# Will this change to a Trainium2 kernel pass its check?

The kernel runs 3 model parts in a row (lintf, moonenc, read2) on the 8 cores of one Trainium2 chip. It is written with Tile and Bass and kept as a source tree under src/, which a build step joins into one file. The check builds it, runs it in the instruction-level simulator with the race detector on, and compares the outputs with a reference. The source before the change passes.

## The change

~~~diff
--- a/src/common/arena.py
+++ b/src/common/arena.py
@@ -13,11 +13,11 @@
     return out
 LINTF_FRONT = rows(
     55296,
-    *((f"x{i}", [128, 1024], BF) for i in range(6)),
+    *((f"x{g}", [128, 2, 1024], BF) for g in range(3)),
     *((f"hn{i}", [128, 1024], BF) for i in range(6)),
     ("hT", [128, 8, 768], BF),
     ("wq", [128, 8, 128], BF), ("wk", [128, 8, 128], BF), ("wv", [128, 8, 128], BF),
-    ("qT", [128, 768], BF), ("kT", [128, 768], BF), ("vaug", [128, 6, 2, 65], BF),
+    ("qz", [128, 2, 768], BF), ("kT", [128, 768], BF), ("vaug", [128, 6, 2, 65], BF),
     ("sT0", [128, 1408], BF), ("sT1", [128, 1408], BF),
     ("elu", [128, 2, 256], F32),
     ("mixn", [128, 6, 128], BF), ("mixT", [128, 768], BF),
@@ -44,7 +44,7 @@
     161792,
     ("m_n", [96, 416], BF), ("m_hT", [104, 4, 96], BF), ("m_hT_all", [104, 4, 768], BF),
     ("m_qk", [128, 6, 2, 52], BF), ("m_rot", [128, 8, 3, 2, 16], F32),
-    ("m_qkT", [52, 2, 768], BF), ("m_vaug", [128, 6, 53], BF), ("m_negm", [128, 6], BF), ("m_inv", [128, 6], F32),
+    ("m_qkT", [128, 2, 768], BF), ("m_vaug", [128, 6, 53], BF), ("m_negm", [128, 6], BF), ("m_inv", [128, 6], F32),
     ("r_gm", [128, 576], BF), ("r_go", [128, 576], BF),
 )
 MOON_LATE = rows(
--- a/src/common/consts.py
+++ b/src/common/consts.py
@@ -11,9 +11,10 @@
         p.affine_select(ident[:], ident[:], [[-1, 128]], ALU.not_equal, 1.0, base=0, channel_multiplier=1).then_inc(s, 1)
         p.affine_select(mask[:, 0:3:2, :], mask[:, 0:3:2, :], [[0, 2], [1, 128]], ALU.is_ge, 0.0, base=0, channel_multiplier=-1).then_inc(s, 1)
 def moon(e):
-    s = e.sem("const")
-    with e.tc.tile_critical(name="ones", done={(s, 2): [e.sb("m_vaug")[:], e.sb("m_h2T")[:]]}):
-        e.pool.memset(e.sb("m_vaug")[:, :, 52:53], 1.0).then_inc(s, 1)
-        e.pool.wait_ge(s, 1)
-        e.pool.memset(e.sb("m_h2T")[96:105, :, :], 1.0).then_inc(s, 1)
+    s, p = e.sem("const"), e.pool
+    with e.tc.tile_critical(name="ones", done={(s, 3): [e.sb("m_vaug")[:], e.sb("m_h2T")[:], e.sb("m_qkT")[:]]}):
+        p.memset(e.sb("m_vaug")[:, :, 52:53], 1.0).then_inc(s, 1)
+        p.memset(e.sb("m_qkT")[:], 0.0).then_inc(s, 1)
+        p.wait_ge(s, 2)
+        p.memset(e.sb("m_h2T")[96:105, :, :], 1.0).then_inc(s, 1)
 
--- a/src/common/exchange.py
+++ b/src/common/exchange.py
@@ -4,7 +4,7 @@
 def gather(cc, out, src, pattern, slot=0):
     n = cc.remote_dma_broadcast_einops(out, src, remote_sem=cc.sems[slot], repeat=pattern)
     cc.wait_inc(cc.sems[slot], n, acquire=[out])
-def scatter(cc, out, src, pattern, slot=0):
+def scatter(cc, out, src, pattern, slot=0, block=False):
     n = cc.remote_dma_broadcast_einops(out, src, remote_sem=cc.sems[slot], rearrange=pattern)
-    cc.wait_inc(cc.sems[slot], n, acquire=[out])
+    cc.wait_inc(cc.sems[slot], n, acquire=[out], block_collective=block)
 
--- a/src/common/pipe.py
+++ b/src/common/pipe.py
@@ -1,7 +1,13 @@
-def accumulate(pe, out, pairs):
+def accumulate(pe, out, pairs, begun=None):
     pairs = list(pairs)
     for k, (lhsT, rhs) in enumerate(pairs):
         last = pe.matmul(out, lhsT, rhs, start=k == 0, stop=k == len(pairs) - 1)
+        if k == 0 and begun is not None:
+            last.then_inc(begun, 1)
+    return last
+def keep_warm(pe, out, ident, rhs, n):
+    for _ in range(n):
+        last = pe.matmul(out, ident, rhs, start=True, stop=True)
     return last
 def transposes(pe, blocks, ident):
     for out, src in blocks:
--- a/src/lintf/attend.py
+++ b/src/lintf/attend.py
@@ -4,10 +4,9 @@
 from src.lintf import config as C
 ALU = mybir.AluOpType
 def scores(e, g):
-    pe, qT, kT = e.pe, e.sb("qT"), e.sb("kT")
-    pe.wait_ge(e.sem("in_qk"), 2 * g + 2)
+    pe, qz, kT = e.pe, e.sb("qz"), e.sb("kT")
+    pe.wait_ge(e.sem("in_qk"), g + 1)
     for h in (0, 1):
-        e64 = slice(64 * h, 64 * h + 64)
         sT = e.sb(f"sT{h}")
         for p in range(g + 1):
             u = g * (g + 1) + h * (g + 1) + p
@@ -17,7 +16,7 @@
                 first = r if p == g else 0
                 at = (256 * r) if p < g or r == 0 else 256
                 keys, tok = slice(256 * p + 128 * r, 256 * p + 128 * r + 128), slice(256 * g + 128 * first, 256 * g + 256)
-                last = pe.matmul(ps[:, at : at + 256 - 128 * first], kT[e64, keys], qT[e64, tok], start=True, stop=True)
+                last = pe.matmul(ps[:, at : at + 256 - 128 * first], kT[:, keys], qz[:, h, tok], start=True, stop=True)
             last.then_inc(e.sem("in_s_ps"), 1)
             if p < g:
                 e.act.wait_ge(e.sem("in_s_ps"), u + 1)
--- a/src/lintf/front.py
+++ b/src/lintf/front.py
@@ -3,19 +3,19 @@
 def section(e):
     s, sb = e.sem, e.sb
     done = {
-        (s("in_vec"), 2): [sb(n)[:] for n in ("ga", "ba", "gm", "bm", "bq", "bk", "bup", "vec2")],
+        (s("in_vec"), 3): [sb(n)[:] for n in ("ga", "ba", "gm", "bm", "bq", "bk", "bup", "vec2")],
         (s("in_ln"), 12): [sb("in_st")[:]],
         (s("in_rstd"), 12): [sb("power")[:]],
-        (s("in_hn"), 6): [sb("in_mv")[:], *(sb(f"x{i}")[:] for i in range(6))],
+        (s("in_hn"), 6): [sb("in_mv")[:], *(sb(f"x{g}")[:] for g in range(3))],
         (s("in_tp"), 3): [sb(f"hn{i}")[:] for i in range(6)],
         (s("in_hT_v"), 2): [e.pairs[0][:], sb("vec")[:]], (s("in_hT_a"), 3): [e.pairs[0][:], sb("vec")[:]],
         (s("in_qk_ps"), 3): [sb("wq")[:], sb("wk")[:]],
         (s("in_v_ps"), 3): [sb("hT")[:], sb("wv")[:]],
         (s("in_xb"), 1): [sb("x_own")[:], sb("row")[:], sb("xb")[:]],
         (s("in_elu"), 6): [sb("vec")[:]],
-        (s("in_qk"), 6): [sb("elu")[:], sb("vec")[:], e.pairs[2][:]],
+        (s("in_qk"), 3): [sb("elu")[:], sb("vec")[:], e.pairs[2][:]],
         (s("in_v"), 3): [sb("bv")[:], e.pairs[2][:]],
-        (s("in_s_ps"), 12): [sb("qT")[:], sb("kT")[:]],
+        (s("in_s_ps"), 12): [sb("qz")[:], sb("kT")[:]],
         (s("in_s0"), 6): [e.pairs[3][:], sb("mask3")[:]], (s("in_s1"), 6): [e.pairs[3][:], sb("mask3")[:]],
         (s("in_mix"), 3): [sb("sT0")[:], sb("sT1")[:], sb("vaug")[:]],
         (s("in_mixn"), 9): [sb("den")[:]],
@@ -24,7 +24,9 @@
     }
     with e.tc.tile_critical(name="lintf_front", done=done):
         e.pool.memset(sb("vaug")[:, :, :, 64:65], 1.0).then_inc(s("in_one"), 1)
-        e.pe.wait_ge(s("in_one"), 1)
+        e.pool.memset(sb("qz")[:], 0.0).then_inc(s("in_one"), 1)
+        for eng in (e.pe, e.dve):
+            eng.wait_ge(s("in_one"), 2)
         norm_in.stats(e, 0)
         norm_in.stats(e, 1)
         norm_in.vectors(e, 0)
@@ -34,6 +36,7 @@
         norm_in.normalize(e, 4)
         norm_in.normalize(e, 5)
         norm_in.vectors(e, 1)
+        norm_in.vectors(e, 2)
         project.prepare(e)
         norm_in.flip(e, 0)
         norm_in.evacuate(e, 0)
--- a/src/lintf/norm_in.py
+++ b/src/lintf/norm_in.py
@@ -2,21 +2,22 @@
 from src.common.arena import BF
 from src.lintf import config as C
 def vectors(e, part):
-    p, vec = e.pool, e.sb("vec" if part == 0 else "vec2")
-    for name, at in ((("ga", C.GA), ("ba", C.BA)), (("gm", C.GM), ("bm", C.BM), ("bup", C.BUP)))[part]:
-        last = p.tensor_copy(vec[:, at : at + e.sb(name).shape[1]], e.sb(name)[:])
-    if part == 0:
+    p, vec, vec2 = e.pool, e.sb("vec"), e.sb("vec2")
+    if part == 1:
         for k, name in enumerate(("bq", "bk")):
             p.tensor_scalar_add(vec[:, C.BQ1 + k : C.BQ1 + k + 1], e.sb(name)[:], 1.0)
             last = p.tensor_scalar_mul(vec[:, C.NBQ + k : C.NBQ + k + 1], e.sb(name)[:], -1.0)
+    else:
+        for name, out, at in ((("ga", vec, C.GA), ("ba", vec, C.BA)), (("gm", vec2, C.GM), ("bm", vec2, C.BM), ("bup", vec2, C.BUP)))[part // 2]:
+            last = p.tensor_copy(out[:, at : at + e.sb(name).shape[1]], e.sb(name)[:])
     last.then_inc(e.sem("in_vec"), 1)
 def stats(e, i):
-    norms.moments(e.dve, e.sb(f"x{i}")[:], e.sb("in_st")[:, i], e.sb("in_mv")[:, i], e.sem("in_ln"), 2 * i)
+    norms.moments(e.dve, e.sb(f"x{i // 2}")[:, i % 2, :], e.sb("in_st")[:, i], e.sb("in_mv")[:, i], e.sem("in_ln"), 2 * i)
     e.pool.wait_ge(e.sem("in_ln"), 2 * i + 2)
     norms.rstd(e.pool, e.sb("in_mv")[:, i], C.EPS, e.sb("power")[:], e.sem("in_rstd"), 2 * i)
 def normalize(e, i):
     e.dve.wait_ge(e.sem("in_rstd"), 2 * i + 2)
-    norms.normalize(e.dve, e.sb(f"hn{i}")[:], e.sb(f"x{i}")[:], e.sb("in_mv")[:, i]).then_inc(e.sem("in_hn"), 1)
+    norms.normalize(e.dve, e.sb(f"hn{i}")[:], e.sb(f"x{i // 2}")[:, i % 2, :], e.sb("in_mv")[:, i]).then_inc(e.sem("in_hn"), 1)
 def flip(e, g):
     pe, ident, bank = e.pe, e.sb("ident"), 2 * (g % 2)
     halves = [e.bank(bank + b, [128, 4, 256], BF) for b in (0, 1)]
@@ -40,7 +41,8 @@
         src, fn = e.bank(bank + b, [128, 4, 256], BF), evac.affine_v if on_dve else evac.affine_a
         for c in range(4):
             k = 4 * b + c
-            last = fn(e.dve if on_dve else e.act, hT[:, k, 256 * g : 256 * g + 256], src[:, c, :], vec[:, C.GA + k : C.GA + k + 1], vec[:, C.BA + k : C.BA + k + 1])
+            out = hT[:, k, 256 * g : 256 * g + 256].rearrange("f (p k) -> f k p", k=2)
+            last = fn(e.dve if on_dve else e.act, out, src[:, c, :].rearrange("f (k p) -> f k p", k=2), vec[:, C.GA + k : C.GA + k + 1], vec[:, C.BA + k : C.BA + k + 1])
         if on_dve or b == 1:
             last.then_inc(e.sem("in_hT_v" if on_dve else "in_hT_a"), 1)
 
--- a/src/lintf/plan.py
+++ b/src/lintf/plan.py
@@ -11,10 +11,9 @@
 def _bcast(ap, n):
     return ap[:].unsqueeze(0).to_broadcast([n, ap.shape[0]])
 def first(ins):
-    x = ins["lintf_x"][:, :].rearrange("(n p) f -> n p f", p=128)
-    x = [(f"x{n}", x[n]) for n in range(6)]
-    wq, wk, wv = ((f"w{n}", _rows(ins[f"lintf_w_{n}"])) for n in "qkv")
-    return [x[0], x[1], x[2], x[3], wq, wk, x[4], wv, x[5]]
+    x = ins["lintf_x"][:, :].rearrange("(g p k) f -> g p k f", p=128, k=2)
+    x = [(f"x{g}", x[g]) for g in range(3)]
+    return [x[0], x[1], *((f"w{n}", _rows(ins[f"lintf_w_{n}"])) for n in "qkv"), x[2]]
 def vectors(ins):
     i = {k[6:]: v for k, v in ins.items() if k.startswith("lintf_")}
     return [("ga", _vec(i["g_a"])), ("ba", _vec(i["b_a"])), ("bq", _vec(i["b_q"])), ("bk", _vec(i["b_k"])), ("bv", _bcast(i["b_v"], 128))]
--- a/src/lintf/project.py
+++ b/src/lintf/project.py
@@ -10,7 +10,7 @@
     v, res, xb, st = e.dve, e.sb("res"), e.sb("xb"), e.sb("o_st")
     for n in (0, 1):
         cols, ps = slice(512 * n, 512 * n + 512), e.bank(n, [96, 512])
-        pipe.accumulate(e.pe, ps, [(e.sb("mix_r")[:, r, :], e.sb("w_o")[:, r, cols]) for r in range(8)]).then_inc(e.sem("o_ps"), 1)
+        pipe.accumulate(e.pe, ps, [(e.sb("mix_r")[:, r, :], e.sb("w_o")[:, r, cols]) for r in range(8)], None if n else e.sem("o_go")).then_inc(e.sem("o_ps"), 1)
         v.wait_ge(e.sem("o_ps"), n + 1)
         v.tensor_tensor(res[:, cols], ps, xb[:, cols], ALU.add).then_inc(e.sem("o_ln"), 1)
         v.wait_ge(e.sem("o_ln"), n + 1)
@@ -48,11 +48,12 @@
         (s("o_hT0"), 1): [sb("h2T")[:], e.pairs[1][:], sb("vec2")[:]],
         (s("o_hT1"), 1): [sb("h2T")[:], e.pairs[1][:], sb("vec2")[:]],
         (s("o_xb"), 1): [sb("xb")[:], sb("row")[:], sb("res")[:]],
+        (s("o_go"), 1): [],
         (s("o_spare"), 1): [sb("spare")[:], sb("power")[:]],
     }
     with exchange.meet(e, [sb("h2T_all")]) as cc:
         with e.tc.tile_critical(name="lintf_project", done=done):
-            e.sp.wait_ge(s("o_ps"), 1)
+            e.sp.wait_ge(s("o_go"), 1)
             last = stream.feed(e, done, loads, n)
             project(e)
             norm(e)
--- a/src/lintf/qkv.py
+++ b/src/lintf/qkv.py
@@ -10,7 +10,7 @@
     if g:
         pe.wait_ge(e.sem("in_hT_v"), g)
     pe.wait_ge(e.sem("in_hT_a"), g + 1)
-    pe.wait_ge(e.sem("in_qk"), 2 * g)
+    pe.wait_ge(e.sem("in_qk"), g)
     for n, w in enumerate(("wq", "wk")):
         last = pipe.accumulate(pe, qk[:, n, :], [(e.sb(w)[:, c, :], hT[:, c, tok]) for c in range(C.KC)])
     last.then_inc(e.sem("in_qk_ps"), 1)
@@ -22,7 +22,7 @@
 def soften(e, g):
     a, vec, elu, qk = e.act, e.sb("vec"), e.sb("elu"), e.bank(4, [128, 2, 256], F32)
     a.wait_ge(e.sem("in_qk_ps"), g + 1)
-    a.wait_ge(e.sem("in_qk"), 2 * g)
+    a.wait_ge(e.sem("in_qk"), g)
     for n in (0, 1):
         last = a.activation(elu[:, n, :], qk[:, n, :], ACTF.Relu, bias=vec[:, C.NBQ + n : C.NBQ + n + 1], scale=-1.0)
     last.then_inc(e.sem("in_elu"), 1)
@@ -35,6 +35,7 @@
     bias = e.sb("bv")[:].rearrange("p (h d) -> p h d", h=2).unsqueeze(1).to_broadcast([128, 2, 2, 64])
     v.tensor_tensor(e.sb("vaug")[:, 2 * g : 2 * g + 2, :, 0:64], ps_v, bias, ALU.add).then_inc(e.sem("in_v"), 1)
     v.wait_ge(e.sem("in_elu"), 2 * g + 2)
-    for n, out in enumerate(("qT", "kT")):
-        v.scalar_tensor_tensor(e.sb(out)[:, tok], qk[:, n, :], vec[:, C.BQ1 + n : C.BQ1 + n + 1], elu[:, n, :], ALU.add, ALU.max).then_inc(e.sem("in_qk"), 1)
+    for n, rows, out in ((0, slice(0, 64), e.sb("qz")[0:64, 0, tok]), (0, slice(64, 128), e.sb("qz")[64:128, 1, tok]), (1, slice(0, 128), e.sb("kT")[:, tok])):
+        last = v.scalar_tensor_tensor(out, qk[rows, n, :], vec[rows, C.BQ1 + n : C.BQ1 + n + 1], elu[rows, n, :], ALU.add, ALU.max)
+    last.then_inc(e.sem("in_qk"), 1)
 
--- a/src/moonenc/handover.py
+++ b/src/moonenc/handover.py
@@ -3,7 +3,7 @@
 from src.lintf import fold
 from src.moonenc import layer, norm
 from src.read2 import table
-def run(e, y0_all, units):
+def run(e, units):
     s, sb = e.sem, e.sb
     done = {
         (s("f_ln"), 7): [sb("m_st")[:], sb("m_mv")[:], sb("m_n")[:], sb("m_ga")[:], e.pairs[1][:], sb("m_hT")[:]],
@@ -20,6 +20,4 @@
             evac.table(e, mybir.ActivationFunctionType.Exp).then_inc(s("f_spare"), 1)
             table.flips(e, done, *units, banks=[4, 5, 6, 7])
         layer.gather_features(cc, e)
-    with exchange.meet(e, [y0_all]) as cc:
-        exchange.gather(cc, y0_all[:, :], sb("y0")[:], "R p c -> S (R p) c")
 
--- a/src/moonenc/layer.py
+++ b/src/moonenc/layer.py
@@ -42,7 +42,7 @@
             evac.table(e, ACTF.Gelu_apprx_tanh).then_inc(s("a_spare"), 1)
             if units[1]:
                 table.flips(e, done, *units, banks=[0, 1])
-        exchange.scatter(cc, sb("m_mix_r")[:], sb("m_mixT")[:], "R p (S t) -> S p R t")
+        exchange.scatter(cc, sb("m_mix_r")[:], sb("m_mixT")[:], "R p (S t) -> S p R t", block=True)
     return n
 def block(e, layer, x, loads, n, units):
     s, sb, last = e.sem, e.sb, layer == C.LAYERS - 1
@@ -51,7 +51,7 @@
     chain = 8 if last else 15
     done = {
         (s("b_o"), 1): [sb("m_mix_r")[:], sb("mw_o")[:]],
-        (s("b_ln"), chain): [x[:], sb("m_st")[:], sb("m_mv")[:], sb("m_n")[:], sb("m_gm")[:], e.pairs[0][:]],
+        (s("b_ln"), chain): [x[:], sb("m_st")[:], sb("m_mv")[:], sb("m_n")[:], sb("m_gm")[:], e.pairs[0][:], sb("ident")[:]],
         (s("b_xb"), 1): [sb("m_bdown")[:]],
         (s("b_up"), 3): [sb("mw_up")[:], sb("m_h2T")[:]],
         (s("b_hid"), 3): [e.pairs[1][:], e.pairs[2][:]],
--- a/src/moonenc/qkv.py
+++ b/src/moonenc/qkv.py
@@ -30,7 +30,7 @@
     e.pe.wait_ge(e.sem("a_rot"), 2 * b + 2)
     blocks = [(ps[:, n, 128 * t : 128 * t + 128], e.sb("m_qk")[:, 3 * b + t, n, :]) for n in (0, 1) for t in range(3)]
     pipe.transposes(e.pe, blocks, e.sb("ident")[:]).then_inc(e.sem("a_qk_tp"), 1)
-    out, eng = e.sb("m_qkT")[:, :, 384 * b : 384 * b + 384], e.dve if b else e.act
+    out, eng = e.sb("m_qkT")[0:52, :, 384 * b : 384 * b + 384], e.dve if b else e.act
     eng.wait_ge(e.sem("a_qk_tp"), b + 1)
     (eng.tensor_copy(out, ps) if b else eng.copy(out, ps)).then_inc(e.sem(f"a_qkT{b}"), 1)
 
--- a/src/read2/readout.py
+++ b/src/read2/readout.py
@@ -83,11 +83,11 @@
         (s("s_acc"), 3 * n): [sb("r_acc")[:], sb("r_l")[:], sb("r_al")[:], sb("r_s")[:], sb("r_send")[:], sb("r_ml")[:], e.pairs[3][:]],
     }
     with e.tc.tile_critical(name="read_out", done=done):
-        for g in (0, 1):
-            logits(e, g)
-            weights(e, g)
-            if g == 0:
-                turn(e, 0)
+        logits(e, 0)
+        weights(e, 0)
+        logits(e, 1)
+        turn(e, 0)
+        weights(e, 1)
         for g in range(n):
             if g + 2 < n:
                 logits(e, g + 2)
--- a/src/schedule.py
+++ b/src/schedule.py
@@ -1,5 +1,5 @@
 from concourse import bass, mybir
-from src.common import arena, consts, stream
+from src.common import arena, consts, exchange, stream
 from src.common.env import Env
 from src.lintf import front, mlp, plan as lintf, project
 from src.moonenc import handover, layer, plan as moonenc
@@ -19,9 +19,11 @@
         front.run(e)
         n = project.run(e, [*lintf.late(ins), *table[4:8]], n, (0, 8))
         n = mlp.run(e, [*moonenc.up(ins, 0), *moonenc.bias(ins), *table[8:10]], [*moonenc.attention(ins, 0), *moonenc.down(ins, 0)], n, (8, 7))
-        handover.run(e, y0_all, (15, 5))
+        handover.run(e, (15, 5))
         consts.moon(e)
         n = layer.attention(e, [*table[10:12], *read2.down(ins)[1:]], n, (20, 4))
+        with exchange.meet(e, [y0_all]) as cc:
+            exchange.gather(cc, y0_all[:, :], e.sb("y0")[:], "R p c -> S (R p) c")
         n = layer.block(e, 0, e.sb("y0"), moonenc.attention(ins, 1), n, (24, 6))
         n = layer.attention(e, [*moonenc.up(ins, 1), *moonenc.down(ins, 1), *read2.gate(ins), *read2.down(ins)[:1], *read2.gains(ins)], n, (30, 0))
         n = layer.block(e, 1, e.sb("m_x"), [], n, (30, 0))
~~~

## Review

The change alters tile shapes in src/common/arena.py: does the layout leave room for x0 to x2, qz and the wider m_qkT, and which tiles share their bytes?

~~~text
$ cat -n src/common/arena.py | sed -n '1,80p'
1	from concourse import mybir
2	BF, F32 = mybir.dt.bfloat16, mybir.dt.float32
3	SIZE = 212480
4	def rows(at, *specs):
5	    out = {}
6	    for name, shape, dtype in specs:
7	        n = 2 if dtype is BF else 4
8	        for d in shape[1:]:
9	            n *= d
10	        out[name] = (at, shape, dtype)
11	        at += n + 31 & ~31
12	    out["end"] = (at, None, None)
13	    return out
14	LINTF_FRONT = rows(
15	    55296,
16	    *((f"x{i}", [128, 1024], BF) for i in range(6)),
17	    *((f"hn{i}", [128, 1024], BF) for i in range(6)),
18	    ("hT", [128, 8, 768], BF),
19	    ("wq", [128, 8, 128], BF), ("wk", [128, 8, 128], BF), ("wv", [128, 8, 128], BF),
20	    ("qT", [128, 768], BF), ("kT", [128, 768], BF), ("vaug", [128, 6, 2, 65], BF),
21	    ("sT0", [128, 1408], BF), ("sT1", [128, 1408], BF),
22	    ("elu", [128, 2, 256], F32),
23	    ("mixn", [128, 6, 128], BF), ("mixT", [128, 768], BF),
24	    ("in_st", [128, 6, 2, 6], F32), ("in_mv", [128, 6, 2], F32), ("den", [128, 4], F32),
25	)
26	LINTF_MID = rows(
27	    116736,
28	    ("w_o", [128, 8, 1024], BF),
29	    ("w_mup", [128, 8, 512], BF), ("w_mdown", [128, 4, 1024], BF),
30	    ("h2T_all", [128, 8, 8, 96], BF), ("hidT", [128, 4, 768], BF),
31	    ("yT0", [128, 8, 4, 96], BF), ("yT1", [128, 8, 4, 96], BF),
32	    ("yr0", [128, 8, 4, 96], BF), ("yr1", [128, 8, 4, 96], BF),
33	    ("mix_r", [128, 8, 96], BF),
34	    ("x_own", [96, 1024], BF), ("row", [96, 1024], BF), ("xb", [96, 1024], F32), ("res", [96, 1024], F32),
35	    ("h2n", [96, 1024], BF), ("h2T", [128, 8, 96], BF),
36	)
37	LINTF_OUT = rows(LINTF_MID["h2n"][0], ("y0", [96, 1024], BF))
38	MOON_W = {
39	    **rows(116736, ("mw_up", [128, 4, 1664], BF), ("m_bdown", [96, 2, 416], BF)),
40	    **rows(133120, ("mw_o", [52, 8, 416], BF)),
41	    **rows(149504, ("mw_down", [128, 13, 416], BF), ("mw_qkv", [104, 4, 3, 52], BF)),
42	}
43	MOON = rows(
44	    161792,
45	    ("m_n", [96, 416], BF), ("m_hT", [104, 4, 96], BF), ("m_hT_all", [104, 4, 768], BF),
46	    ("m_qk", [128, 6, 2, 52], BF), ("m_rot", [128, 8, 3, 2, 16], F32),
47	    ("m_qkT", [52, 2, 768], BF), ("m_vaug", [128, 6, 53], BF), ("m_negm", [128, 6], BF), ("m_inv", [128, 6], F32),
48	    ("r_gm", [128, 576], BF), ("r_go", [128, 576], BF),
49	)
50	MOON_LATE = rows(
51	    180224,
52	    *((f"m_pT{k}", [128, 768], BF) for k in range(3)),
53	    ("m_mixn", [128, 6, 52], BF), ("m_mixT", [52, 768], BF), ("m_mix_r", [52, 8, 96], BF),
54	    ("m_hid", [128, 13, 96], BF), ("m_h2T", [128, 4, 96], BF),
55	)
56	MOON_X = rows(192512, ("m_x", [96, 416], F32), ("m_xb", [96, 416], F32))
57	MOON_OUT = rows(161792 + 832 + 768, ("y1_all", [96, 8, 416], BF), ("m_y", [96, 416], BF))
58	TABLE = {
59	    **rows(0, *((f"tab{k}", [128, 4, 576], BF) for k in range(12))),
60	    **rows(55296, *((f"tabT{k}", [128, 5, 512], BF) for k in range(12))),
61	}
62	READ_W = {
63	    **rows(139776, ("r_wd1", [96, 8, 576], BF)),
64	    **rows(196096, ("r_wd0", [96, 8, 576], BF), ("r_gu", [96, 6, 2, 192], BF)),
65	}
66	READ = {
67	    **rows(
68	        170880,
69	        ("r_x", [128, 576], BF), ("r_h", [128, 576], BF), ("r_hT6", [96, 6, 128], BF), ("r_a", [128, 192], F32),
70	        ("r_hid", [128, 192], BF), ("r_hidT", [96, 2, 128], BF), ("r_ss", [128, 2], F32),
71	    ),
72	    **rows(
73	        116736,
74	        *((f"r_p{k}", [128, 1024], BF) for k in range(2)), *((f"r_pT{k}", [128, 8, 128], BF) for k in range(2)),
75	        ("r_acc", [128, 576], F32), ("r_h2", [128, 576], BF), ("r_hT", [128, 5, 128], BF),
76	    ),
77	    **rows(149504, ("r_o", [128, 8, 576], BF), ("r_send", [128, 576], BF)),
78	    **rows(
79	        180224,
80	        ("r_hidT_all", [96, 8, 2, 128], BF), *((f"r_dg{k}", [128, 128], BF) for k in range(8)), ("r_out", [128, 576], BF),
~~~

The printed rows put m_qkT at 173856 to 176928 with the same bytes per partition as before, inside yT0 and yT1, and the qz growth ends before 116736. Hazards: in_vec parts, in_one and in_qk counts, o_go early loads, readout order. Which done entries does the front hold?

~~~text
$ cat -n src/lintf/front.py | sed -n '1,62p'
1	from src.common import exchange
2	from src.lintf import attend, norm_in, project, qkv
3	def section(e):
4	    s, sb = e.sem, e.sb
5	    done = {
6	        (s("in_vec"), 2): [sb(n)[:] for n in ("ga", "ba", "gm", "bm", "bq", "bk", "bup", "vec2")],
7	        (s("in_ln"), 12): [sb("in_st")[:]],
8	        (s("in_rstd"), 12): [sb("power")[:]],
9	        (s("in_hn"), 6): [sb("in_mv")[:], *(sb(f"x{i}")[:] for i in range(6))],
10	        (s("in_tp"), 3): [sb(f"hn{i}")[:] for i in range(6)],
11	        (s("in_hT_v"), 2): [e.pairs[0][:], sb("vec")[:]], (s("in_hT_a"), 3): [e.pairs[0][:], sb("vec")[:]],
12	        (s("in_qk_ps"), 3): [sb("wq")[:], sb("wk")[:]],
13	        (s("in_v_ps"), 3): [sb("hT")[:], sb("wv")[:]],
14	        (s("in_xb"), 1): [sb("x_own")[:], sb("row")[:], sb("xb")[:]],
15	        (s("in_elu"), 6): [sb("vec")[:]],
16	        (s("in_qk"), 6): [sb("elu")[:], sb("vec")[:], e.pairs[2][:]],
17	        (s("in_v"), 3): [sb("bv")[:], e.pairs[2][:]],
18	        (s("in_s_ps"), 12): [sb("qT")[:], sb("kT")[:]],
19	        (s("in_s0"), 6): [e.pairs[3][:], sb("mask3")[:]], (s("in_s1"), 6): [e.pairs[3][:], sb("mask3")[:]],
20	        (s("in_mix"), 3): [sb("sT0")[:], sb("sT1")[:], sb("vaug")[:]],
21	        (s("in_mixn"), 9): [sb("den")[:]],
22	        (s("in_mix_tp"), 3): [sb("mixn")[:], sb("ident")[:]],
23	        (s("in_mixT"), 3): [sb("mixT")[:], e.pairs[1][:]],
24	    }
25	    with e.tc.tile_critical(name="lintf_front", done=done):
26	        e.pool.memset(sb("vaug")[:, :, :, 64:65], 1.0).then_inc(s("in_one"), 1)
27	        e.pe.wait_ge(s("in_one"), 1)
28	        norm_in.stats(e, 0)
29	        norm_in.stats(e, 1)
30	        norm_in.vectors(e, 0)
31	        for i in range(2, 6):
32	            norm_in.normalize(e, i - 2)
33	            norm_in.stats(e, i)
34	        norm_in.normalize(e, 4)
35	        norm_in.normalize(e, 5)
36	        norm_in.vectors(e, 1)
37	        project.prepare(e)
38	        norm_in.flip(e, 0)
39	        norm_in.evacuate(e, 0)
40	        norm_in.flip(e, 1)
41	        norm_in.evacuate(e, 1)
42	        qkv.project(e, 0)
43	        qkv.soften(e, 0)
44	        qkv.activate(e, 0)
45	        norm_in.flip(e, 2)
46	        norm_in.evacuate(e, 2)
47	        qkv.project(e, 1)
48	        qkv.soften(e, 1)
49	        attend.scores(e, 0)
50	        qkv.activate(e, 1)
51	        qkv.project(e, 2)
52	        qkv.soften(e, 2)
53	        attend.mix(e, 0)
54	        attend.scores(e, 1)
55	        qkv.activate(e, 2)
56	        attend.mix(e, 1)
57	        attend.scores(e, 2)
58	        attend.mix(e, 2)
59	def run(e):
60	    with exchange.meet(e, [e.sb("mix_r")]) as cc:
61	        section(e)
62	        exchange.scatter(cc, e.sb("mix_r")[:], e.sb("mixT")[:], "R p (S t) -> S p R t")
~~~

The shared semaphores decide which waits must move with the new counts. This search asks, over the whole of src, who waits on or increments in_vec, in_one, in_qk and in_elu.

~~~text
$ grep -rnE '"in_vec"|"in_one"|"in_qk"|"in_elu"|"in_hT_|"in_xb"' src
src/common/sems.py:9:    "dve1": "in_hT_v o_hT0 m_y0 a_qkT1 s_acc e_out1",
src/common/sems.py:13:    "act0": "in_hT_a o_hT1 m_gelu a_qkT0 b_hid s_p e_out0",
src/lintf/norm_in.py:12:    last.then_inc(e.sem("in_vec"), 1)
src/lintf/norm_in.py:24:        pe.wait_ge(e.sem("in_hT_a"), 1)
src/lintf/norm_in.py:37:            eng.wait_ge(e.sem("in_vec"), 1)
src/lintf/norm_in.py:45:            last.then_inc(e.sem("in_hT_v" if on_dve else "in_hT_a"), 1)
src/lintf/project.py:8:    e.pool.tensor_tensor(e.sb("xb")[:], e.sb("x_own")[:], e.sb("row")[:], ALU.add).then_inc(e.sem("in_xb"), 1)
src/lintf/front.py:6:        (s("in_vec"), 2): [sb(n)[:] for n in ("ga", "ba", "gm", "bm", "bq", "bk", "bup", "vec2")],
src/lintf/front.py:11:        (s("in_hT_v"), 2): [e.pairs[0][:], sb("vec")[:]], (s("in_hT_a"), 3): [e.pairs[0][:], sb("vec")[:]],
src/lintf/front.py:14:        (s("in_xb"), 1): [sb("x_own")[:], sb("row")[:], sb("xb")[:]],
src/lintf/front.py:15:        (s("in_elu"), 6): [sb("vec")[:]],
src/lintf/front.py:16:        (s("in_qk"), 6): [sb("elu")[:], sb("vec")[:], e.pairs[2][:]],
src/lintf/front.py:26:        e.pool.memset(sb("vaug")[:, :, :, 64:65], 1.0).then_inc(s("in_one"), 1)
src/lintf/front.py:27:        e.pe.wait_ge(s("in_one"), 1)
src/lintf/attend.py:8:    pe.wait_ge(e.sem("in_qk"), 2 * g + 2)
src/lintf/attend.py:35:        pe.wait_ge(e.sem("in_hT_v"), 1)
src/lintf/attend.py:36:        pe.wait_ge(e.sem("in_hT_a"), 2)
src/lintf/qkv.py:11:        pe.wait_ge(e.sem("in_hT_v"), g)
src/lintf/qkv.py:12:    pe.wait_ge(e.sem("in_hT_a"), g + 1)
src/lintf/qkv.py:13:    pe.wait_ge(e.sem("in_qk"), 2 * g)
src/lintf/qkv.py:25:    a.wait_ge(e.sem("in_qk"), 2 * g)
src/lintf/qkv.py:28:    last.then_inc(e.sem("in_elu"), 1)
src/lintf/qkv.py:29:    a.wait_ge(e.sem("in_elu"), 2 * g + 1)
src/lintf/qkv.py:30:    a.activation(elu[:], elu[:], ACTF.Exp, scale=-1.0).then_inc(e.sem("in_elu"), 1)
src/lintf/qkv.py:37:    v.wait_ge(e.sem("in_elu"), 2 * g + 2)
src/lintf/qkv.py:39:        v.scalar_tensor_tensor(e.sb(out)[:, tok], qk[:, n, :], vec[:, C.BQ1 + n : C.BQ1 + n + 1], elu[:, n, :], ALU.add, ALU.max).then_inc(e.sem("in_qk"), 1)
~~~

This read asks what the readers of the vec tile wait for in the LinTF qkv stage, since bq and bk move to the second vector part.

~~~text
$ cat -n src/lintf/qkv.py | sed -n '1,39p'
1	from concourse import mybir
2	from src.common import pipe
3	from src.common.arena import F32
4	from src.lintf import config as C
5	ALU, ACTF = mybir.AluOpType, mybir.ActivationFunctionType
6	def project(e, g):
7	    pe, hT = e.pe, e.sb("hT")
8	    tok = slice(256 * g, 256 * g + 256)
9	    qk, v = e.bank(4, [128, 2, 256], F32), e.bank(5, [128, 2, 128], F32)
10	    if g:
11	        pe.wait_ge(e.sem("in_hT_v"), g)
12	    pe.wait_ge(e.sem("in_hT_a"), g + 1)
13	    pe.wait_ge(e.sem("in_qk"), 2 * g)
14	    for n, w in enumerate(("wq", "wk")):
15	        last = pipe.accumulate(pe, qk[:, n, :], [(e.sb(w)[:, c, :], hT[:, c, tok]) for c in range(C.KC)])
16	    last.then_inc(e.sem("in_qk_ps"), 1)
17	    pe.wait_ge(e.sem("in_v"), g)
18	    for t in (0, 1):
19	        rows = slice(256 * g + 128 * t, 256 * g + 128 * t + 128)
20	        last = pipe.accumulate(pe, v[:, t, :], [(hT[:, c, rows], e.sb("wv")[:, c, :]) for c in range(C.KC)])
21	    last.then_inc(e.sem("in_v_ps"), 1)
22	def soften(e, g):
23	    a, vec, elu, qk = e.act, e.sb("vec"), e.sb("elu"), e.bank(4, [128, 2, 256], F32)
24	    a.wait_ge(e.sem("in_qk_ps"), g + 1)
25	    a.wait_ge(e.sem("in_qk"), 2 * g)
26	    for n in (0, 1):
27	        last = a.activation(elu[:, n, :], qk[:, n, :], ACTF.Relu, bias=vec[:, C.NBQ + n : C.NBQ + n + 1], scale=-1.0)
28	    last.then_inc(e.sem("in_elu"), 1)
29	    a.wait_ge(e.sem("in_elu"), 2 * g + 1)
30	    a.activation(elu[:], elu[:], ACTF.Exp, scale=-1.0).then_inc(e.sem("in_elu"), 1)
31	def activate(e, g):
32	    v, vec, elu, tok = e.dve, e.sb("vec"), e.sb("elu"), slice(256 * g, 256 * g + 256)
33	    qk, ps_v = e.bank(4, [128, 2, 256], F32), e.bank(5, [128, 2, 2, 64], F32)
34	    v.wait_ge(e.sem("in_v_ps"), g + 1)
35	    bias = e.sb("bv")[:].rearrange("p (h d) -> p h d", h=2).unsqueeze(1).to_broadcast([128, 2, 2, 64])
36	    v.tensor_tensor(e.sb("vaug")[:, 2 * g : 2 * g + 2, :, 0:64], ps_v, bias, ALU.add).then_inc(e.sem("in_v"), 1)
37	    v.wait_ge(e.sem("in_elu"), 2 * g + 2)
38	    for n, out in enumerate(("qT", "kT")):
39	        v.scalar_tensor_tensor(e.sb(out)[:, tok], qk[:, n, :], vec[:, C.BQ1 + n : C.BQ1 + n + 1], elu[:, n, :], ALU.add, ALU.max).then_inc(e.sem("in_qk"), 1)
~~~

The evacuation stage also reads vec and now writes hT through an interleaving view. This read asks which waits stand before evacuate, normalize and flip in norm_in.py, and in what row order hn is transposed.

~~~text
$ cat -n src/lintf/norm_in.py | sed -n '1,45p'
1	from src.common import evac, norms, pipe
2	from src.common.arena import BF
3	from src.lintf import config as C
4	def vectors(e, part):
5	    p, vec = e.pool, e.sb("vec" if part == 0 else "vec2")
6	    for name, at in ((("ga", C.GA), ("ba", C.BA)), (("gm", C.GM), ("bm", C.BM), ("bup", C.BUP)))[part]:
7	        last = p.tensor_copy(vec[:, at : at + e.sb(name).shape[1]], e.sb(name)[:])
8	    if part == 0:
9	        for k, name in enumerate(("bq", "bk")):
10	            p.tensor_scalar_add(vec[:, C.BQ1 + k : C.BQ1 + k + 1], e.sb(name)[:], 1.0)
11	            last = p.tensor_scalar_mul(vec[:, C.NBQ + k : C.NBQ + k + 1], e.sb(name)[:], -1.0)
12	    last.then_inc(e.sem("in_vec"), 1)
13	def stats(e, i):
14	    norms.moments(e.dve, e.sb(f"x{i}")[:], e.sb("in_st")[:, i], e.sb("in_mv")[:, i], e.sem("in_ln"), 2 * i)
15	    e.pool.wait_ge(e.sem("in_ln"), 2 * i + 2)
16	    norms.rstd(e.pool, e.sb("in_mv")[:, i], C.EPS, e.sb("power")[:], e.sem("in_rstd"), 2 * i)
17	def normalize(e, i):
18	    e.dve.wait_ge(e.sem("in_rstd"), 2 * i + 2)
19	    norms.normalize(e.dve, e.sb(f"hn{i}")[:], e.sb(f"x{i}")[:], e.sb("in_mv")[:, i]).then_inc(e.sem("in_hn"), 1)
20	def flip(e, g):
21	    pe, ident, bank = e.pe, e.sb("ident"), 2 * (g % 2)
22	    halves = [e.bank(bank + b, [128, 4, 256], BF) for b in (0, 1)]
23	    if g == 2:
24	        pe.wait_ge(e.sem("in_hT_a"), 1)
25	    for t in (0, 1):
26	        i = 2 * g + t
27	        pe.wait_ge(e.sem("in_hn"), i + 1)
28	        src = e.sb(f"hn{i}")
29	        for b in (0, 1):
30	            last = pipe.transposes(pe, [(halves[b][:, c, 128 * t : 128 * t + 128], src[:, 4 * b + c :: 8]) for c in range(4)], ident[:])
31	    last.then_inc(e.sem("in_tp"), 1)
32	def evacuate(e, g):
33	    vec, hT, bank = e.sb("vec"), e.sb("hT"), 2 * (g % 2)
34	    for eng in (e.dve, e.act):
35	        eng.wait_ge(e.sem("in_tp"), g + 1)
36	        if g == 0:
37	            eng.wait_ge(e.sem("in_vec"), 1)
38	    for b in (0, 1):
39	        on_dve = b == 0 and g > 0
40	        src, fn = e.bank(bank + b, [128, 4, 256], BF), evac.affine_v if on_dve else evac.affine_a
41	        for c in range(4):
42	            k = 4 * b + c
43	            last = fn(e.dve if on_dve else e.act, hT[:, k, 256 * g : 256 * g + 256], src[:, c, :], vec[:, C.GA + k : C.GA + k + 1], vec[:, C.BA + k : C.BA + k + 1])
44	        if on_dve or b == 1:
45	            last.then_inc(e.sem("in_hT_v" if on_dve else "in_hT_a"), 1)
~~~

The readout now issues logits 1 before turn 0 and both share the PE queue. This read asks which banks and waits logits, weights and turn hold.

~~~text
$ cat -n src/read2/readout.py | sed -n '1,80p'
1	from concourse import mybir
2	from src.common import pipe
3	from src.common.arena import BF
4	from src.read2 import config as C
5	ALU, ACTF, AX = mybir.AluOpType, mybir.ActivationFunctionType, mybir.AxisListType
6	LAST = C.GROUPS - 1
7	def _max(e, g):
8	    return e.sb("r_ml")[:, 0:1] if g == LAST else e.sb("r_m")[:, g : g + 1]
9	def logits(e, g):
10	    if g > 1:
11	        e.pe.wait_ge(e.sem("s_p"), g - 1)
12	    for n in (0, 1):
13	        ps, tabT, hT = e.bank(2 * (g % 2) + n, [128, 512]), e.sb(f"tabT{2 * g + n}"), e.sb("r_hT")
14	        rows = [128, 128, 128, 128, 64]
15	        last = pipe.accumulate(e.pe, ps, [(hT[:k, c, :], tabT[:k, c, :]) for c, k in enumerate(rows)])
16	    last.then_inc(e.sem("s_l"), 1)
17	def weights(e, g):
18	    v, a, s, m, nm = e.dve, e.act, e.sem("s_m"), _max(e, g), e.sb("r_nm")[:, g : g + 1]
19	    ps, own = e.bank(2 * (g % 2), [128, 1024]), e.sb("r_fin")[:, 0:1]
20	    v.wait_ge(e.sem("s_l"), g + 1)
21	    v.tensor_reduce(own if g else m, ps, AX.X, ALU.max).then_inc(s, 1)
22	    v.wait_ge(s, 3 * g + 1)
23	    if g:
24	        v.tensor_tensor(m, own, _max(e, g - 1), ALU.max).then_inc(s, 1)
25	    else:
26	        v.tensor_copy(e.sb("r_fin")[:, 1:2], m).then_inc(s, 1)
27	    v.wait_ge(s, 3 * g + 2)
28	    v.tensor_scalar_mul(nm, m, -1.0).then_inc(s, 1)
29	    a.wait_ge(s, 3 * g + 3)
30	    if g > 1:
31	        a.wait_ge(e.sem("s_t"), g - 1)
32	    a.activation(e.sb(f"r_p{g % 2}")[:], ps, ACTF.Exp, bias=nm, accum_out=e.sb("r_s")[:, g : g + 1]).then_inc(e.sem("s_p"), 1)
33	    if g:
34	        a.activation(e.sb("r_al")[:, g : g + 1], _max(e, g - 1), ACTF.Exp, bias=nm).then_inc(e.sem("s_al"), 1)
35	def turn(e, g):
36	    ps, p = e.bank(4 + g % 2, [128, 8, 128], BF), e.sb(f"r_p{g % 2}")
37	    e.pe.wait_ge(e.sem("s_p"), g + 1)
38	    if g > 1:
39	        e.pe.wait_ge(e.sem("s_pT"), g - 1)
40	    pipe.transposes(e.pe, [(ps[:, b, :], p[:, 128 * b : 128 * b + 128]) for b in range(8)], e.sb("ident")[:]).then_inc(e.sem("s_t"), 1)
41	    e.act.wait_ge(e.sem("s_t"), g + 1)
42	    if g > 1:
43	        e.act.wait_ge(e.sem("s_o"), g - 1)
44	    e.act.copy(e.sb(f"r_pT{g % 2}")[:], ps).then_inc(e.sem("s_pT"), 1)
45	def gather(e, g):
46	    e.pe.wait_ge(e.sem("s_pT"), g + 1)
47	    if g:
48	        e.pe.wait_ge(e.sem("s_acc"), 3 * g)
49	    halves = [e.bank(6 + n, [128, C.HALF]) for n in (0, 1)]
50	    for b in range(8):
51	        for n in (0, 1):
52	            rows = e.sb(f"tab{2 * g + b // 4}")[:, b % 4, C.HALF * n : C.HALF * n + C.HALF]
53	            last = e.pe.matmul(halves[n], e.sb(f"r_pT{g % 2}")[:, b, :], rows, start=b == 0, stop=b == 7)
54	    last.then_inc(e.sem("s_o"), 1)
55	def add(e, g):
56	    v, acc, l, s = e.dve, e.sb("r_acc"), e.sb("r_l"), e.sem("s_acc")
57	    out = e.sb("r_send") if g == LAST else acc
58	    total = e.sb("r_ml")[:, 1:2] if g == LAST else l[:, g : g + 1]
59	    v.wait_ge(e.sem("s_o"), g + 1)
60	    if g:
61	        v.wait_ge(e.sem("s_al"), g)
62	        v.wait_ge(s, 3 * g)
63	    for n in (0, 1):
64	        ps, cols = e.bank(6 + n, [128, C.HALF]), slice(C.HALF * n, C.HALF * n + C.HALF)
65	        if g:
66	            v.scalar_tensor_tensor(out[:, cols], acc[:, cols], e.sb("r_al")[:, g : g + 1], ps, ALU.mult, ALU.add).then_inc(s, 1)
67	        else:
68	            v.tensor_copy(out[:, cols], ps).then_inc(s, 1)
69	    if g:
70	        v.scalar_tensor_tensor(total, l[:, g - 1 : g], e.sb("r_al")[:, g : g + 1], e.sb("r_s")[:, g : g + 1], ALU.mult, ALU.add).then_inc(s, 1)
71	    else:
72	        v.tensor_copy(total, e.sb("r_s")[:, 0:1]).then_inc(s, 1)
73	def section(e):
74	    s, sb, n = e.sem, e.sb, C.GROUPS
75	    done = {
76	        (s("s_l"), n): [sb("r_hT")[:], *(sb(f"tabT{k}")[:] for k in range(12))],
77	        (s("s_m"), 3 * n): [sb("r_m")[:], sb("r_fin")[:]],
78	        (s("s_p"), n): [e.pairs[0][:], e.pairs[1][:], sb("r_nm")[:], sb("r_s")[:]],
79	        (s("s_al"), n - 1): [sb("r_m")[:], sb("r_nm")[:], sb("r_al")[:]],
80	        (s("s_t"), n): [sb("r_p0")[:], sb("r_p1")[:], sb("ident")[:]],
~~~

The grep showed in_vec waited on at norm_in.py line 37 alone, at 1, and qkv.py lines 27 and 39 read the bias columns that part 1 now writes. Which semaphore counts do the moments and rstd chains produce, and on which engine?

~~~text
$ cat -n src/common/norms.py | sed -n '1,17p'
1	from concourse import mybir
2	ALU = mybir.AluOpType
3	def moments(v, x, st, mv, sem, n):
4	    parts = st.shape[1]
5	    w = x.shape[1] // parts
6	    for k in range(parts):
7	        last = v.bn_stats(st[:, k, :], x[:, k * w : (k + 1) * w])
8	    last.then_inc(sem, 1)
9	    v.wait_ge(sem, n + 1)
10	    v.bn_aggr(mv, st).then_inc(sem, 1)
11	def rstd(pool, mv, eps, power, sem, n):
12	    var = mv[:, 1:2]
13	    pool.tensor_scalar_add(var, var, eps).then_inc(sem, 1)
14	    pool.wait_ge(sem, n + 1)
15	    pool.tensor_tensor(var, var, power[: mv.shape[0], :], ALU.pow).then_inc(sem, 1)
16	def normalize(eng, out, x, mv):
17	    return eng.tensor_scalar(out, x, mv[:, 0:1], mv[:, 1:2], ALU.subtract, ALU.mult)
~~~

The column positions of GA, BA, BQ1 and NBQ within vec are not printed yet. This search asks for the config values, to see whether the bias columns lie apart from the columns that evacuate reads.

~~~text
$ grep -rnE 'BQ|GA|BA|GM|BM|BUP|EPS|KC' src/lintf/config.py
2:WIDTH, KC = 1024, 8
3:EPS, DEN = 1e-5, 1e-6
7:GA, BA, BQ1, BK1, NBQ, NBK = 0, 8, 16, 17, 18, 19
8:GM, BM, BUP = 0, 8, 16
~~~

The config puts BQ1 to NBK at columns 16 to 19 of vec, apart from GA and BA at 0 to 15, and rstd increments in_rstd before part 1 on Pool. The o_go hazard and prepare, which Pool runs after the vector parts, lie in project.py. This read asks what prepare and the done entries there use, and which SP wait stands before the loads.

~~~text
$ cat -n src/lintf/project.py | sed -n '1,63p'
1	from concourse import mybir
2	from src.common import evac, exchange, norms, pipe, stream
3	from src.common.arena import BF
4	from src.lintf import config as C
5	from src.read2 import table
6	ALU, ACTF = mybir.AluOpType, mybir.ActivationFunctionType
7	def prepare(e):
8	    e.pool.tensor_tensor(e.sb("xb")[:], e.sb("x_own")[:], e.sb("row")[:], ALU.add).then_inc(e.sem("in_xb"), 1)
9	def project(e):
10	    v, res, xb, st = e.dve, e.sb("res"), e.sb("xb"), e.sb("o_st")
11	    for n in (0, 1):
12	        cols, ps = slice(512 * n, 512 * n + 512), e.bank(n, [96, 512])
13	        pipe.accumulate(e.pe, ps, [(e.sb("mix_r")[:, r, :], e.sb("w_o")[:, r, cols]) for r in range(8)]).then_inc(e.sem("o_ps"), 1)
14	        v.wait_ge(e.sem("o_ps"), n + 1)
15	        v.tensor_tensor(res[:, cols], ps, xb[:, cols], ALU.add).then_inc(e.sem("o_ln"), 1)
16	        v.wait_ge(e.sem("o_ln"), n + 1)
17	        last = v.bn_stats(st[:, n, :], res[:, cols])
18	    last.then_inc(e.sem("o_ln"), 1)
19	    v.wait_ge(e.sem("o_ln"), 3)
20	    v.bn_aggr(e.sb("o_mv")[:], st[:]).then_inc(e.sem("o_ln"), 1)
21	def norm(e):
22	    p, v, mv, vec, h2T = e.pool, e.dve, e.sb("o_mv")[:], e.sb("vec2"), e.sb("h2T")
23	    p.wait_ge(e.sem("o_ln"), 4)
24	    norms.rstd(p, mv, C.EPS, e.sb("power")[:], e.sem("o_ln"), 4)
25	    v.wait_ge(e.sem("o_ln"), 6)
26	    norms.normalize(v, e.sb("h2n")[:], e.sb("res")[:], mv).then_inc(e.sem("o_hn"), 1)
27	    e.pe.wait_ge(e.sem("o_hn"), 1)
28	    for b, eng, fn in ((0, v, evac.affine_v), (1, e.act, evac.affine_a)):
29	        ps = e.bank(2 + b, [128, 4, 96], BF)
30	        pipe.transposes(e.pe, [(ps[:, c, :], e.sb("h2n")[:, 4 * b + c :: 8]) for c in range(4)], e.sb("ident")[:]).then_inc(e.sem("o_tp"), 1)
31	        eng.wait_ge(e.sem("o_tp"), b + 1)
32	        for c in range(4):
33	            k = 4 * b + c
34	            last = fn(eng, h2T[:, k, :], ps[:, c, :], vec[:, C.GM + k : C.GM + k + 1], vec[:, C.BM + k : C.BM + k + 1])
35	        last.then_inc(e.sem(f"o_hT{b}"), 1)
36	def carry(e, n):
37	    p = e.pool
38	    p.wait_ge(e.sem("o_ln"), 6)
39	    p.wait_ge(e.sem(f"ring{n % stream.RING}"), 16)
40	    p.tensor_tensor(e.sb("xb")[:], e.sb("res")[:], e.sb("row")[:], ALU.add).then_inc(e.sem("o_xb"), 1)
41	def run(e, loads, n, units):
42	    s, sb = e.sem, e.sb
43	    done = {
44	        (s("o_ps"), 2): [sb("mix_r")[:], sb("w_o")[:]],
45	        (s("o_ln"), 6): [sb("o_st")[:], e.pairs[0][:]],
46	        (s("o_hn"), 1): [sb("o_mv")[:]],
47	        (s("o_tp"), 2): [sb("h2n")[:]],
48	        (s("o_hT0"), 1): [sb("h2T")[:], e.pairs[1][:], sb("vec2")[:]],
49	        (s("o_hT1"), 1): [sb("h2T")[:], e.pairs[1][:], sb("vec2")[:]],
50	        (s("o_xb"), 1): [sb("xb")[:], sb("row")[:], sb("res")[:]],
51	        (s("o_spare"), 1): [sb("spare")[:], sb("power")[:]],
52	    }
53	    with exchange.meet(e, [sb("h2T_all")]) as cc:
54	        with e.tc.tile_critical(name="lintf_project", done=done):
55	            e.sp.wait_ge(s("o_ps"), 1)
56	            last = stream.feed(e, done, loads, n)
57	            project(e)
58	            norm(e)
59	            carry(e, n)
60	            evac.table(e, ACTF.Gelu_apprx_tanh).then_inc(s("o_spare"), 1)
61	            table.flips(e, done, *units, banks=[4, 5, 6, 7])
62	        exchange.gather(cc, sb("h2T_all")[:], sb("h2T")[:], "R p c t -> S p R c t")
63	    return last
~~~

The readout order is decided by lines 85 to 99 of readout.py, not read yet. This read asks which done entries and loop follow, and whether the PE order can wait on itself.

~~~text
$ cat -n src/read2/readout.py | sed -n '80,99p'
80	        (s("s_t"), n): [sb("r_p0")[:], sb("r_p1")[:], sb("ident")[:]],
81	        (s("s_pT"), n): [e.pairs[2][:]],
82	        (s("s_o"), n): [sb("r_pT0")[:], sb("r_pT1")[:], *(sb(f"tab{k}")[:] for k in range(12))],
83	        (s("s_acc"), 3 * n): [sb("r_acc")[:], sb("r_l")[:], sb("r_al")[:], sb("r_s")[:], sb("r_send")[:], sb("r_ml")[:], e.pairs[3][:]],
84	    }
85	    with e.tc.tile_critical(name="read_out", done=done):
86	        for g in (0, 1):
87	            logits(e, g)
88	            weights(e, g)
89	            if g == 0:
90	                turn(e, 0)
91	        for g in range(n):
92	            if g + 2 < n:
93	                logits(e, g + 2)
94	            if g + 1 < n:
95	                turn(e, g + 1)
96	            if g + 2 < n:
97	                weights(e, g + 2)
98	            gather(e, g)
99	            add(e, g)
~~~

The PE order in readout.py lines 86 to 99 holds no self-wait. The o_go hazard rests on what the late loads write: does any of them hit mix_r or w_o, which the remaining matmuls read?

~~~text
$ cat -n src/lintf/plan.py | sed -n '8,29p'
8	    return ap[:, :].rearrange("(p c) n -> p c n", p=128)
9	def _vec(ap):
10	    return ap[:].rearrange("(p c) -> p c", p=128)
11	def _bcast(ap, n):
12	    return ap[:].unsqueeze(0).to_broadcast([n, ap.shape[0]])
13	def first(ins):
14	    x = ins["lintf_x"][:, :].rearrange("(n p) f -> n p f", p=128)
15	    x = [(f"x{n}", x[n]) for n in range(6)]
16	    wq, wk, wv = ((f"w{n}", _rows(ins[f"lintf_w_{n}"])) for n in "qkv")
17	    return [x[0], x[1], x[2], x[3], wq, wk, x[4], wv, x[5]]
18	def vectors(ins):
19	    i = {k[6:]: v for k, v in ins.items() if k.startswith("lintf_")}
20	    return [("ga", _vec(i["g_a"])), ("ba", _vec(i["b_a"])), ("bq", _vec(i["b_q"])), ("bk", _vec(i["b_k"])), ("bv", _bcast(i["b_v"], 128))]
21	def middle(ins):
22	    i = {k[6:]: v for k, v in ins.items() if k.startswith("lintf_")}
23	    return [
24	        ("row", _bcast(i["b_o"], 96)), ("w_o", i["w_o"][:, :].rearrange("(r p) n -> p r n", p=128)),
25	        ("gm", _vec(i["g_m"])), ("bm", _vec(i["b_m"])), ("bup", _vec(i["b_mup"])),
26	        ("w_mup", _rows(i["w_mup"])), ("w_mdown", _rows(i["w_mdown"])),
27	    ]
28	def late(ins):
29	    return [("row", _bcast(ins["lintf_b_mdown"], 96))]
~~~

The late loads name row alone, so with table[4:8] they miss mix_r and w_o, which closes the o_go hazard for those tiles. The bias columns stay open: does the check report the unordered accesses of vec as a data race?

## Verdict

1. The old norm_in.vectors part 0 wrote GA, BA, BQ1 and NBQ before one in_vec increment. norm_in.py line 37 waits for 1 on DVE and Activation, so it covered the bias columns 16 to 19.
2. The change writes those columns in part 1, which brings in_vec to 2, after the Pool rstd of tile 5. Line 37 stays at 1, and the diff adds no wait for 2.
3. Activation reads NBQ (qkv.py line 27) behind in_qk_ps 1. That follows PE's flips (in_hn 4, hence in_rstd 8) and in_vec 1. DVE reads BQ1 (line 39) behind in_rstd 12 at most. Both counts precede part 1 on Pool, so these accesses are unordered. This weighs most.
4. Closed: qz ends below 116736, in_one 2 guards its zeros, and in_qk counts of g+1 and g match one increment per group. The hT view restores token order. The readout's PE order has no self-wait (readout.py 30 to 43, 86 to 99). The late load writes row, not mix_r or w_o.
5. Outcome: likely a data race on vec.

Forecast: data race.

## The check

~~~text
tile_stack_lintf_moonenc_read2.py: 37 modules, 1244 lines
E   concourse.bass_interp.WorkerRaceCondition: Worker process crashed during simulation: 1 (exit code 1), 2 (exit code 1), 3 (exit code 1), 4 (exit code 1), 5 (exit code 1), 6 (exit code 1), 7 (exit code 1), 8 (exit code 1)
E   Worker 1 raised bass_rust.RaceCondition: Single-core race (core 0)
E   READ(timed_kernel/vec_213) without proper synchronization with prior op WRITE(timed_kernel/vec_213) which is Pool instruction #29, but this READ is only synchronized with Pool instructions through #23.
E   Prior Instruction I-294 :  PL TensorScalarPtr out=[dt.float32@timed_kernel/vec_213_set+18:[[20, 128], [1, 1]]] in=[dt.bfloat16@timed_kernel/bq_136_set:[[1, 128], [1, 1]], -1] op0=AluOpType.mult reverse0=False op1=AluOpType.bypass reverse1=False apply_transpose=False is_tensor_scalar_addr=False is_scalar_tensor_tensor=False is_tensor_tensor_scan=False negate_second_output=False  layer=timed_kernel
E   Current Instruction I-396 : ACT Activation wait:S[dve2]>=0 out=[dt.float32@timed_kernel/elu_216_set:[[512, 128], [1, 256]]] in=[dt.float32@pair2_set:[[1024, 128], [1, 256]], dt.float32@timed_kernel/vec_213_set+18:[[20, 128], [1, 1]], -1, 0] func=ActivationFunctionType.Relu  layer=timed_kernel
E   Prior WRITE AP: PhysicalAccessPattern(ap=[[20, 128], [1, 1]], offset=18, dtype=dt.float32, dynamic_ap_info=None, memref='timed_kernel/vec_213', memsetref='timed_kernel/vec_213_set', shape_register=None, bass_ap=None)
E   Current READ AP: PhysicalAccessPattern(ap=[[20, 128], [1, 1]], offset=18, dtype=dt.float32, dynamic_ap_info=None, memref='timed_kernel/vec_213', memsetref='timed_kernel/vec_213_set', shape_register=None, bass_ap=None)
E   Shadow view of prior WRITE:173
E   Shadow view of current READ:173
E   Prior Instruction Traceback:
E     File "test_sim_stack_lintf_moonenc_read2.py", line 1161, in test_tile_stack_lintf_moonenc_read2
E       _rtest()
E     File "test_sim_stack_lintf_moonenc_read2.py", line 867, in test_tile_stack_lintf_moonenc_read2
E       _ret = tile_stack_lintf_moonenc_read2_kernel(tc, ins, outs)
E     File "src/main.py:8, in tile_stack_lintf_moonenc_read2_kernel
E       schedule__run(tc, ins, outs)
E     File "src/schedule.py:19, in schedule__run
E       lintf_front__run(e)
E     File "src/lintf/front.py:64, in lintf_front__run
E       lintf_front__section(e)
E     File "src/lintf/front.py:38, in lintf_front__section
E       lintf_norm_in__vectors(e, 1)
E     File "src/lintf/norm_in.py:9, in lintf_norm_in__vectors
E       last = p.tensor_scalar_mul(vec[:, lintf_config__NBQ + k : lintf_config__NBQ + k + 1], e.sb(name)[:], -1.0)
E   Current Instruction Traceback:
E     File "test_sim_stack_lintf_moonenc_read2.py", line 1161, in test_tile_stack_lintf_moonenc_read2
E       _rtest()
E     File "test_sim_stack_lintf_moonenc_read2.py", line 867, in test_tile_stack_lintf_moonenc_read2
E       _ret = tile_stack_lintf_moonenc_read2_kernel(tc, ins, outs)
E     File "src/main.py:8, in tile_stack_lintf_moonenc_read2_kernel
E       schedule__run(tc, ins, outs)
E     File "src/schedule.py:19, in schedule__run
E       lintf_front__run(e)
E     File "src/lintf/front.py:64, in lintf_front__run
E       lintf_front__section(e)
E     File "src/lintf/front.py:46, in lintf_front__section
E       lintf_qkv__soften(e, 0)
E     File "src/lintf/qkv.py:27, in lintf_qkv__soften
E       last = a.activation(elu[:, n, :], qk[:, n, :], lintf_qkv__ACTF.Relu, bias=vec[:, lintf_config__NBQ + n : lintf_config__NBQ + n + 1], scale=-1.0)
E   caused by RuntimeError: in instruction I-396: OpDebugInfo(OpDebugInfoData { op_name: None, tensorizer_id: None, filename: Some("tile_stack_lintf_moonenc_read2.py"), lineno: Some(485), bass_funcname: Some("lintf_qkv__soften"), kernel_name: Some("test_tile_stack_lintf_moonenc_read2:timed_kernel"), 
E   (The other workers' errors are in this exception's `raised`, and on stderr.)
1 failed
~~~

## Finding the cause

The check answered that the vec accesses are reported: Activation instruction I-396 reads column 18 of vec, which Pool instruction I-294 writes, unsynchronised. This read is to show the current text of soften and activate: which wait stands before the read of NBQ?

~~~text
$ cat -n src/lintf/qkv.py | sed -n '20,42p'
20	        last = pipe.accumulate(pe, v[:, t, :], [(hT[:, c, rows], e.sb("wv")[:, c, :]) for c in range(C.KC)])
21	    last.then_inc(e.sem("in_v_ps"), 1)
22	def soften(e, g):
23	    a, vec, elu, qk = e.act, e.sb("vec"), e.sb("elu"), e.bank(4, [128, 2, 256], F32)
24	    a.wait_ge(e.sem("in_qk_ps"), g + 1)
25	    a.wait_ge(e.sem("in_qk"), g)
26	    for n in (0, 1):
27	        last = a.activation(elu[:, n, :], qk[:, n, :], ACTF.Relu, bias=vec[:, C.NBQ + n : C.NBQ + n + 1], scale=-1.0)
28	    last.then_inc(e.sem("in_elu"), 1)
29	    a.wait_ge(e.sem("in_elu"), 2 * g + 1)
30	    a.activation(elu[:], elu[:], ACTF.Exp, scale=-1.0).then_inc(e.sem("in_elu"), 1)
31	def activate(e, g):
32	    v, vec, elu, tok = e.dve, e.sb("vec"), e.sb("elu"), slice(256 * g, 256 * g + 256)
33	    qk, ps_v = e.bank(4, [128, 2, 256], F32), e.bank(5, [128, 2, 2, 64], F32)
34	    v.wait_ge(e.sem("in_v_ps"), g + 1)
35	    bias = e.sb("bv")[:].rearrange("p (h d) -> p h d", h=2).unsqueeze(1).to_broadcast([128, 2, 2, 64])
36	    v.tensor_tensor(e.sb("vaug")[:, 2 * g : 2 * g + 2, :, 0:64], ps_v, bias, ALU.add).then_inc(e.sem("in_v"), 1)
37	    v.wait_ge(e.sem("in_elu"), 2 * g + 2)
38	    for n, rows, out in ((0, slice(0, 64), e.sb("qz")[0:64, 0, tok]), (0, slice(64, 128), e.sb("qz")[64:128, 1, tok]), (1, slice(0, 128), e.sb("kT")[:, tok])):
39	        last = v.scalar_tensor_tensor(out, qk[rows, n, :], vec[rows, C.BQ1 + n : C.BQ1 + n + 1], elu[rows, n, :], ALU.add, ALU.max)
40	    last.then_inc(e.sem("in_qk"), 1)
~~~

The order of the bias write relative to the other Pool work decides whether a wait for in_vec can block. This read asks which sections of the front precede and follow vectors part 1 in the changed file.

~~~text
$ cat -n src/lintf/front.py | sed -n '24,64p'
24	    }
25	    with e.tc.tile_critical(name="lintf_front", done=done):
26	        e.pool.memset(sb("vaug")[:, :, :, 64:65], 1.0).then_inc(s("in_one"), 1)
27	        e.pool.memset(sb("qz")[:], 0.0).then_inc(s("in_one"), 1)
28	        for eng in (e.pe, e.dve):
29	            eng.wait_ge(s("in_one"), 2)
30	        norm_in.stats(e, 0)
31	        norm_in.stats(e, 1)
32	        norm_in.vectors(e, 0)
33	        for i in range(2, 6):
34	            norm_in.normalize(e, i - 2)
35	            norm_in.stats(e, i)
36	        norm_in.normalize(e, 4)
37	        norm_in.normalize(e, 5)
38	        norm_in.vectors(e, 1)
39	        norm_in.vectors(e, 2)
40	        project.prepare(e)
41	        norm_in.flip(e, 0)
42	        norm_in.evacuate(e, 0)
43	        norm_in.flip(e, 1)
44	        norm_in.evacuate(e, 1)
45	        qkv.project(e, 0)
46	        qkv.soften(e, 0)
47	        qkv.activate(e, 0)
48	        norm_in.flip(e, 2)
49	        norm_in.evacuate(e, 2)
50	        qkv.project(e, 1)
51	        qkv.soften(e, 1)
52	        attend.scores(e, 0)
53	        qkv.activate(e, 1)
54	        qkv.project(e, 2)
55	        qkv.soften(e, 2)
56	        attend.mix(e, 0)
57	        attend.scores(e, 1)
58	        qkv.activate(e, 2)
59	        attend.mix(e, 1)
60	        attend.scores(e, 2)
61	        attend.mix(e, 2)
62	def run(e):
63	    with exchange.meet(e, [e.sb("mix_r")]) as cc:
64	        section(e)
~~~

The ident entry in b_ln stayed open in the review. This read asks where the block's matmul stages use ident and which counts of b_ln follow, to judge whether a second fault lies behind the race.

~~~text
$ cat -n src/moonenc/mlp.py | sed -n '1,34p'
1	from concourse import mybir
2	from src.common import pipe
3	from src.moonenc import config as C
4	ALU, ACTF = mybir.AluOpType, mybir.ActivationFunctionType
5	def project(e, x):
6	    ps = e.bank(0, [96, 416])
7	    pipe.accumulate(e.pe, ps, [(e.sb("m_mix_r")[:, r, :], e.sb("mw_o")[:, r, :]) for r in range(8)]).then_inc(e.sem("b_o"), 1)
8	    e.dve.wait_ge(e.sem("b_o"), 1)
9	    e.dve.tensor_tensor(e.sb("m_x")[:], ps, x, ALU.add).then_inc(e.sem("b_ln"), 1)
10	    e.dve.wait_ge(e.sem("b_ln"), 1)
11	def carry(e, layer):
12	    e.pool.wait_ge(e.sem("b_ln"), 8)
13	    e.pool.tensor_tensor(e.sb("m_xb")[:], e.sb("m_x")[:], e.sb("m_bdown")[:, layer, :], ALU.add).then_inc(e.sem("b_xb"), 1)
14	def up(e):
15	    w, h = e.sb("mw_up"), e.sb("m_h2T")
16	    e.pe.wait_ge(e.sem("b_ln"), 8)
17	    for k, (lo, hi) in enumerate(((0, 5), (5, 10), (10, 13))):
18	        ps = e.bank(2 + k, [128, hi - lo, 96])
19	        for m in range(lo, hi):
20	            last = pipe.accumulate(e.pe, ps[:, m - lo, :], [(w[: 104 + (c == 3), c, m::13], h[: 104 + (c == 3), c, :]) for c in range(C.KC)])
21	        last.then_inc(e.sem("b_up"), 1)
22	        e.act.wait_ge(e.sem("b_up"), k + 1)
23	        e.act.activation(e.sb("m_hid")[:, lo:hi, :], ps, ACTF.Gelu_apprx_tanh).then_inc(e.sem("b_hid"), 1)
24	def down(e, out):
25	    ps, hid, w = e.bank(5, [96, 416]), e.sb("m_hid"), e.sb("mw_down")
26	    for m in range(C.MC):
27	        if m % 5 == 0:
28	            e.pe.wait_ge(e.sem("b_hid"), m // 5 + 1)
29	        last = e.pe.matmul(ps, hid[:, m, :], w[:, m, :], start=m == 0, stop=m == C.MC - 1)
30	    last.then_inc(e.sem("b_dn"), 1)
31	    e.dve.wait_ge(e.sem("b_dn"), 1)
32	    e.dve.wait_ge(e.sem("b_xb"), 1)
33	    e.dve.tensor_tensor(out, ps, e.sb("m_xb")[:], ALU.add).then_inc(e.sem("b_y"), 1)
34	    e.dve.wait_ge(e.sem("b_y"), 1)
~~~

This search asks, over the whole of src, which lines name ident, keep_warm or the begun argument.

~~~text
$ grep -rnE '"ident"|keep_warm|begun' src
src/common/arena.py:88:    ("ident", [128, 128], BF), ("mask3", [128, 3, 128], BF),
src/common/pipe.py:1:def accumulate(pe, out, pairs, begun=None):
src/common/pipe.py:5:        if k == 0 and begun is not None:
src/common/pipe.py:6:            last.then_inc(begun, 1)
src/common/pipe.py:8:def keep_warm(pe, out, ident, rhs, n):
src/common/consts.py:4:    ident, mask, s = e.sb("ident"), e.sb("mask3"), e.sem("const")
src/moonenc/norm.py:15:    pipe.transposes(e.pe, [(ps[:, c, :], rows[:, c::4]) for c in range(C.KC)], e.sb("ident")[:]).then_inc(sem, 1)
src/moonenc/layer.py:18:        (s("a_mix_tp"), 2): [sb("m_mixn")[:], sb("ident")[:]],
src/moonenc/layer.py:54:        (s("b_ln"), chain): [x[:], sb("m_st")[:], sb("m_mv")[:], sb("m_n")[:], sb("m_gm")[:], e.pairs[0][:], sb("ident")[:]],
src/moonenc/attend.py:19:    pe, qkT, ident = e.pe, e.sb("m_qkT"), e.sb("ident")
src/moonenc/attend.py:46:    pipe.transposes(e.pe, [(flat[:, t, :], rows[:, t, :]) for t in range(3)], e.sb("ident")[:]).then_inc(e.sem("a_mix_tp"), 1)
src/moonenc/qkv.py:32:    pipe.transposes(e.pe, blocks, e.sb("ident")[:]).then_inc(e.sem("a_qk_tp"), 1)
src/read2/down.py:19:    pipe.transposes(e.pe, blocks, e.sb("ident")[:]).then_inc(e.sem("d_t"), 1)
src/read2/down.py:29:        (s("d_t"), 2): [sb("r_h2")[:], sb("r_hT")[:], sb("ident")[:], e.pairs[1][:]],
src/read2/readout.py:40:    pipe.transposes(e.pe, [(ps[:, b, :], p[:, 128 * b : 128 * b + 128]) for b in range(8)], e.sb("ident")[:]).then_inc(e.sem("s_t"), 1)
src/read2/readout.py:80:        (s("s_t"), n): [sb("r_p0")[:], sb("r_p1")[:], sb("ident")[:]],
src/read2/merge.py:12:        (s("e_ps"), 2): [sb("r_o")[:], *(d[:] for d in dg), sb("ident")[:]],
src/read2/merge.py:27:            v.tensor_scalar(dg[r][:], sb("ident")[:], w[:, r : r + 1], fin[:, 3:4], ALU.mult, ALU.mult).then_inc(s("e_dg"), 1)
src/read2/gate.py:17:    pipe.transposes(e.pe, [(ps[:, c, :], e.sb("r_h")[:, c::6]) for c in range(C.KC6)], e.sb("ident")[:]).then_inc(e.sem("g_t"), 1)
src/read2/gate.py:33:    pipe.transposes(e.pe, [(flat[:, m, :], hid[:, 96 * m : 96 * m + 96]) for m in (0, 1)], e.sb("ident")[:]).then_inc(s, 1)
src/read2/gate.py:42:        (s("g_h"), 6): [sb("r_hT6")[:], sb("r_gu")[:], sb("r_a")[:], sb("r_hid")[:], sb("r_hidT")[:], sb("ident")[:], e.pairs[0][:], e.pairs[1][:]],
src/read2/table.py:17:    done[(s("t_ps"), count)] = [e.sb("ident")[:], *(e.sb(f"tab{k}")[:] for k in sorted(pieces))]
src/read2/table.py:24:        pipe.transposes(e.pe, blocks, e.sb("ident")[:]).then_inc(s("t_ps"), 1)
src/build.py:179:    order, begun = [], set()
src/build.py:182:        begun.add(name)
src/build.py:185:            if x not in begun and (x in m.strong or not any(needs(x, y, set()) for y in begun - set(order))):
src/build.py:190:        if name not in begun:
src/lintf/norm_in.py:22:    pe, ident, bank = e.pe, e.sb("ident"), 2 * (g % 2)
src/lintf/project.py:30:        pipe.transposes(e.pe, [(ps[:, c, :], e.sb("h2n")[:, 4 * b + c :: 8]) for c in range(4)], e.sb("ident")[:]).then_inc(e.sem("o_tp"), 1)
src/lintf/front.py:22:        (s("in_mix_tp"), 3): [sb("mixn")[:], sb("ident")[:]],
src/lintf/fold.py:7:        last = pipe.accumulate(e.pe, ps[:, 128 * c : 128 * c + 128], [(yr[:, r, c, :], e.sb("ident")[:]) for r in range(8)])
src/lintf/attend.py:55:    pipe.transposes(pe, [(flat[:, t, :], mixn[:, t, :]) for t in (0, 1)], e.sb("ident")[:]).then_inc(e.sem("in_mix_tp"), 1)
~~~

These lines showed soften with waits on in_qk_ps and in_qk but none on in_vec, and that norm.py line 15 transposes with ident. Does one wait for in_vec 2 in soften make the changed kernel pass?

The message names Activation instruction I-396, reading column 18 of vec (NBQ) at qkv.py line 27 in soften(e, 0), against Pool instruction I-294, writing it at norm_in.py line 9. The read is synchronized with Pool only through #23, while the write is #29. The change moved bq and bk from part 0 to part 1 of norm_in.vectors, called at front.py line 38 after the last rstd, so they complete at in_vec 2. The readers' only in_vec wait, in evacuate, stayed at 1, which once covered them. Activation reaches soften through in_qk_ps 1, which needs no more than in_hn 4. DVE's read of BQ1 at line 39 follows in_elu, so a wait in soften for group 0 orders that read too.

~~~diff
--- a/src/lintf/qkv.py
+++ b/src/lintf/qkv.py
@@ -23,6 +23,8 @@
     a, vec, elu, qk = e.act, e.sb("vec"), e.sb("elu"), e.bank(4, [128, 2, 256], F32)
     a.wait_ge(e.sem("in_qk_ps"), g + 1)
     a.wait_ge(e.sem("in_qk"), g)
+    if g == 0:
+        a.wait_ge(e.sem("in_vec"), 2)
     for n in (0, 1):
         last = a.activation(elu[:, n, :], qk[:, n, :], ACTF.Relu, bias=vec[:, C.NBQ + n : C.NBQ + n + 1], scale=-1.0)
     last.then_inc(e.sem("in_elu"), 1)
~~~

The race on vec should vanish: Activation waits for the bias columns, and DVE follows through in_elu. Pool reaches in_vec 2 without needing soften, so no deadlock is expected. The kernel likely passes; a second fault in the unread parts stays possible.

~~~text
tile_stack_lintf_moonenc_read2.py: 37 modules, 1246 lines
Relative error of output 0 in the simulator: 3.109e-03
Relative error of output 1 in the simulator: 3.564e-03
Relative error of output 2 in the simulator: 8.972e-03
1 passed
~~~

## Why

The change moved the Pool writes of columns BQ1 to NBK of tile vec, in src/lintf/norm_in.py, from part 0 of vectors to part 1, so the in_vec increment behind them became the second. The wait in evacuate stayed at 1, and ahead of its NBQ read soften in src/lintf/qkv.py waited only for in_qk_ps and in_qk. The run reported a RaceCondition: that read was synchronized with Pool through #23, while the write was #29. With a wait for in_vec 2 added in soften for group 0 and the rest of the change kept, the check passed.

In these runs, the Activation read of NBQ held where Activation had waited for the in_vec count of the part that wrote it, 1 before the change and 2 after the patch, and raced where that wait was lower.

Read before the verdict: src/common/arena.py:1-80, src/lintf/front.py:1-62, src/lintf/qkv.py:1-39, src/lintf/norm_in.py:1-45, src/read2/readout.py:1-80, src/common/norms.py:1-17, src/lintf/project.py:1-63, src/read2/readout.py:80-99, src/lintf/plan.py:8-29.
